# Will this change to a Trainium2 kernel pass its check?

The kernel runs 3 model parts in a row (f5, fnetb, gmlpl) on the 8 cores of one Trainium2 chip. It is written with Tile and Bass and kept as a source tree under src/, which a build step joins into one file. The check builds it, runs it in the instruction-level simulator with the race detector on, and compares the outputs with a reference. The source before the change passes.

## The change

~~~diff
--- a/src/fnetb/ffn.py
+++ b/src/fnetb/ffn.py
@@ -2,7 +2,7 @@
 from src.fnetb.config import HALF_D, KD, KF, MINE
 ALU, ACTF = mybir.AluOpType, mybir.ActivationFunctionType
 def up(nc, arena, s, f, consts, i, marks):
-    bias, hidden = (f.bu0, f.bu1)[i], []
+    bias, hidden = f.bu[i], []
     for g in range(4):
         out = arena.bank(2 + g, 3 * MINE)
         for c in range(3):
--- a/src/fnetb/layer.py
+++ b/src/fnetb/layer.py
@@ -2,10 +2,10 @@
 from src.common.warm import warm
 from src.fnetb import ffn, mix, norm1
 from src.fnetb.config import EPS, WARM_END, WARM_NORM
-def run(nc, arena, s, f, cols, consts, i):
+def run(nc, arena, s, f, cols, consts, i, stream):
     x, x_own = f.x[i], (f.xp, f.x2)[i]
     norm = Norm(nc, s, EPS, f.stats[:, :, :], f.mv[:, :], f.rstd[:, :], consts.minus_half[:, :])
-    turned = mix.over_tokens(nc, arena, s, f, x)
+    turned = mix.over_tokens(nc, arena, s, f, x, stream)
     read = mix.over_features(nc, arena, s, f, x_own, turned, norm)
     warm(nc, arena, consts, 2, WARM_NORM)
     marks, res = norm1.first_norm(nc, arena, s, f, cols, consts, i, norm)
@@ -13,7 +13,7 @@
     ffn.down(nc, arena, s, f, i, hidden, read, res)
     s.up("pe", warm(nc, arena, consts, 2, WARM_END[i]))
     s.keep(x[:, :, :], f.ct[:, :, :, :], f.uT[:, :, :], f.cosd[:, :, :], f.sind[:, :, :], x_own[:, :], f.xT[:, :, :], *f.up[i].all(), *f.down[i].all(),
-           (f.bu0, f.bu1)[i][:, :], f.hT[:, :, :], cols.cols[:, :], consts.all[:, :], consts.ones[:, :], *arena.banks(*range(8)), by="pe act dve")
-    s.keep(f.z[:, :], f.zn[:, :], f.res[:, :], f.stats[:, :, :], f.mv[:, :], f.rstd[:, :], f.nbias[:, :], (f.ga0, f.ga1)[i][:, :], (f.bab0, f.bab1)[i][:, :],
+           f.bu[i][:, :], f.hT[:, :, :], cols.cols[:, :], consts.all[:, :], consts.ones[:, :], *arena.banks(*range(8)), by="pe act dve")
+    s.keep(f.z[:, :], f.zn[:, :], f.res[:, :], f.stats[:, :, :], f.mv[:, :], f.rstd[:, :], f.nbias[:, :], f.ga[:, :], f.bab[:, :],
            consts.minus_half[:, :], by="act dve pool")
 
--- a/src/fnetb/loads.py
+++ b/src/fnetb/loads.py
@@ -9,9 +9,4 @@
 def weights(f, ins, i):
     table = [(dst[:, :, :], chunks(ins["fnetb_" + n])) for n, dst in (("cos_d", f.cosd), ("sin_d", f.sind))] if i == 0 else []
     return table + f.up[i].loads(ins[f"fnetb_w_m{i}up"]) + f.down[i].loads(ins[f"fnetb_w_m{i}down"])
-def vectors(f, ins, i):
-    names = {"ga": "g_a", "ba": "b_a", "gb": "g_b", "bb": "b_b"}
-    out = [(getattr(f, f"{v}{i}")[:, :], ins[f"fnetb_{n}{i}"].partition_broadcast(128)) for v, n in names.items()]
-    out.append((getattr(f, f"bd{i}")[:, :], ins[f"fnetb_b_m{i}down"].partition_broadcast(128)))
-    return out + [((f.bu0, f.bu1)[i][:, :], ins[f"fnetb_b_m{i}up"].unsqueeze(0))]
 
--- a/src/fnetb/mix.py
+++ b/src/fnetb/mix.py
@@ -1,13 +1,15 @@
 from concourse import mybir
 from src.fnetb.config import HALF_D, KD, MINE, SLOTS
 ALU = mybir.AluOpType
-def over_tokens(nc, arena, s, f, x):
+def over_tokens(nc, arena, s, f, x, stream):
     marks = []
     for k in range(KD):
         out = arena.bank(k, 2 * MINE)
         for j in range(SLOTS):
             last = nc.tensor.matmul(out, x[:, j, k * 128 : (k + 1) * 128], f.ct[:, j, :, :], start=j == 0, stop=j == SLOTS - 1)
         done = s.up("pe", last)
+        if k == 0:
+            stream.step(nc.tensor)
         if k % 2:
             s.wait(nc.vector, done)
             marks.append(s.up("dve", nc.vector.tensor_copy(f.uT[:, k, :], out)))
--- a/src/fnetb/norm1.py
+++ b/src/fnetb/norm1.py
@@ -23,8 +23,7 @@
             else:
                 s.wait(nc.scalar, turned)
                 marks.append(s.up("act", nc.scalar.activation(f.xT[:, k, :], src, ACTF.Identity, bias=b, scale=g)))
-    ga, bab = (f.ga0, f.ga1)[i], (f.bab0, f.bab1)[i]
     s.wait(nc.gpsimd, *scaled)
-    s.wait(nc.gpsimd, s.up("pool", nc.gpsimd.tensor_tensor(f.res[:, :], f.zn[:, :], ga[:, :], ALU.mult)))
-    return marks, s.up("pool", nc.gpsimd.tensor_tensor(f.res[:, :], f.res[:, :], bab[:, :], ALU.add))
+    s.wait(nc.gpsimd, s.up("pool", nc.gpsimd.tensor_tensor(f.res[:, :], f.zn[:, :], f.ga[:, :], ALU.mult)))
+    return marks, s.up("pool", nc.gpsimd.tensor_tensor(f.res[:, :], f.res[:, :], f.bab[:, :], ALU.add))
 
--- a/src/fnetb/norm2.py
+++ b/src/fnetb/norm2.py
@@ -2,23 +2,24 @@
 from src.common.norm import Norm
 from src.fnetb.config import EPS, HALF_D
 ALU = mybir.AluOpType
-def second_norm(nc, s, f, consts, i, out16):
+def second_norm(nc, s, f, consts, i, out16, stream):
     norm = Norm(nc, s, EPS, f.stats2[:, :, :], f.mv2[:, :], f.rstd2[:, :], consts.minus_half[:, :])
     for h in range(2):
         at = slice(h * HALF_D, (h + 1) * HALF_D)
         s.wait(nc.vector, s.up("dve", nc.vector.tensor_tensor(f.z[:, at], f.z[:, at], f.recv[h][:, :], ALU.add)))
         norm.part(h, f.z[:, at])
+        if h == 1:
+            stream.step(nc.vector)
     norm.finish()
-    gb, bb = (f.gb0, f.gb1)[i], (f.bb0, f.bb1)[i]
     s.wait(nc.vector, norm.ready)
     for h in range(2):
         at = slice(h * HALF_D, (h + 1) * HALF_D)
-        s.wait(nc.vector, s.up("dve", nc.vector.scalar_tensor_tensor(f.z[:, at], f.z[:, at], f.mv2[:, 0:1], gb[:, at], ALU.subtract, ALU.mult)))
-        last = s.up("dve", nc.vector.scalar_tensor_tensor(out16[:, at], f.z[:, at], f.rstd2[:, :], bb[:, at], ALU.mult, ALU.add), *((out16,) if i == 0 else ()))
-    s.keep(f.recv[0][:, :], f.recv[1][:, :], f.stats2[:, :, :], f.mv2[:, :], f.rstd2[:, :], consts.minus_half[:, :], f.z[:, :], gb[:, :], bb[:, :], by="dve pool")
+        s.wait(nc.vector, s.up("dve", nc.vector.scalar_tensor_tensor(f.z[:, at], f.z[:, at], f.mv2[:, 0:1], f.gb[:, at], ALU.subtract, ALU.mult)))
+        last = s.up("dve", nc.vector.scalar_tensor_tensor(out16[:, at], f.z[:, at], f.rstd2[:, :], f.bb[:, at], ALU.mult, ALU.add), *((out16,) if i == 0 else ()))
+    s.keep(f.recv[0][:, :], f.recv[1][:, :], f.stats2[:, :, :], f.mv2[:, :], f.rstd2[:, :], consts.minus_half[:, :], f.z[:, :], f.gb[:, :], f.bb[:, :], by="dve pool")
     if i == 0:
         s.wait(nc.gpsimd, last)
         s.wait(nc.gpsimd, s.up("pool", nc.gpsimd.tensor_scalar(f.x2[:, :], f.z[:, :], f.rstd2[:, :], None, ALU.mult)))
-        s.up("pool", nc.gpsimd.tensor_tensor(f.x2[:, :], f.x2[:, :], bb[:, :], ALU.add), f.x2[:, :])
+        s.up("pool", nc.gpsimd.tensor_tensor(f.x2[:, :], f.x2[:, :], f.bb[:, :], ALU.add), f.x2[:, :])
     return last
 
--- a/src/fnetb/plan.py
+++ b/src/fnetb/plan.py
@@ -11,16 +11,15 @@
         self.up = [Cols(arena, region, f"fn_up{i}", [128, KD, HALF_FF], 2) for i, region in enumerate((first, second))]
         self.down = [Rows(arena, region, f"fn_down{i}", [128, KF, D], 2) for i, region in enumerate((first, second))]
         lay(Region(*zones["fnet"]), ct_rows=([128, 2, SLOTS * 128], BF16), ct_turn=([128, 2, SLOTS, 128], BF16))
-        rows = {f"{v}{i}": ([128, D], BF16) for i in (0, 1) for v in ("ga", "ba", "gb", "bb", "bd")}
-        lay(Region(*zones["proj"]), **rows)
+        lay(Region(*zones["proj"]), rows=([1, 5 * D], BF16), ga=([128, D], BF16), gb=([128, D], BF16), bb=([128, D], BF16))
         lay(Region(*zones["act"]), x0=([128, SLOTS, D], BF16), uT=([128, KD, 2 * MINE], BF16), z=([128, D], F32), zn=([128, D], BF16),
             xT=([128, KD, MINE], BF16), hT=([128, KF, MINE], BF16), part0=([128, HALF_D], BF16), part1=([128, HALF_D], BF16),
             recv0=([128, HALF_D], BF16), recv1=([128, HALF_D], BF16), res=([128, D], F32))
-        lay(Region(*zones["front"]), bu0=([1, HALF_FF], BF16), bu1=([1, HALF_FF], BF16), x2=([128, D], F32), bab0=([128, D], F32), bab1=([128, D], F32),
+        lay(Region(*zones["front"]), bu0=([1, HALF_FF], BF16), bu1=([1, HALF_FF], BF16), x2=([128, D], F32), bab=([128, D], F32), spare=([128, D], F32),
             nx16=([128, D], BF16), xp=([128, D], BF16), x1=([128, SLOTS, D], BF16))
         lay(Region(*zones["small"]), stats=([128, 2, 6], F32), mv=([128, 2], F32), rstd=([128, 1], F32), nbias=([128, 1], F32),
             stats2=([128, 2, 6], F32), mv2=([128, 2], F32), rstd2=([128, 1], F32))
         self.ct = arena.place("fn_ct", zones["ct"][0], [128, SLOTS, 2, MINE], BF16)
-        self.x = (self.x0, self.x1)
+        self.x, self.bu = (self.x0, self.x1), (self.bu0, self.bu1)
         self.part, self.recv = (self.part0, self.part1), (self.recv0, self.recv1)
 
--- /dev/null
+++ b/src/fnetb/vectors.py
@@ -0,0 +1,21 @@
+from src.fnetb.config import D, HALF_D
+ROWS = ("g_a", "b_a", "b_down", "g_b", "b_b")
+def load(f, ins, i):
+    names = [f"fnetb_b_m{i}down" if r == "b_down" else f"fnetb_{r}{i}" for r in ROWS]
+    rows = [(f.rows[:, n * D : (n + 1) * D], ins[name].unsqueeze(0)) for n, name in enumerate(names)]
+    return rows + [(f.bu[i][:, :], ins[f"fnetb_b_m{i}up"].unsqueeze(0))]
+def spread(nc, arena, s, f, consts):
+    read = []
+    for n, (dst, parts) in enumerate(((f.ga, (0,)), (f.bab, (1, 2)), (f.gb, (3,)), (f.bb, (4,)))):
+        pair = 2 + 2 * (n % 2)
+        if n >= 2:
+            s.wait(nc.tensor, read[n - 2])
+        for h in range(2):
+            for part in parts:
+                at = part * D + h * HALF_D
+                last = nc.tensor.matmul(arena.bank(pair + h, HALF_D), consts.ones[0:1, :], f.rows[:, at : at + HALF_D], start=part == parts[0], stop=part == parts[-1])
+        s.wait(nc.scalar, s.up("pe", last))
+        src = arena.psum[pair // 2][:, :].rearrange("p (h c) -> p h c", h=2)[:, :, 0:HALF_D]
+        read.append(s.up("act", nc.scalar.copy(dst[:, :].rearrange("p (h c) -> p h c", h=2), src), dst[:, :]))
+    s.keep(f.rows[:, :], consts.ones[:, :], *arena.banks(2, 4), by="pe act")
+
--- a/src/schedule.py
+++ b/src/schedule.py
@@ -9,7 +9,7 @@
 from src.f5.config import BLOCK, CORES, D, FF, OWN
 from src.f5.plan import Buffers
 from src.fnetb import layer as fnet
-from src.fnetb import loads, norm2
+from src.fnetb import loads, norm2, vectors
 from src.fnetb.plan import Buffers as FnetBuffers
 from src.gmlpl import gate, total
 from src.gmlpl import norm as gm_norm
@@ -41,18 +41,16 @@
         at += n
 def blocks_of(out, rows, n):
     return [(out[256 * (n - 1 - k) : 256 * (n - k), :].rearrange("(c i) d -> c i d", i=BLOCK), rows[:, BLOCK * k : BLOCK * (k + 1), :]) for k in range(n)]
-def gmlp_loads(nc, stream, g, ins, pid):
+def gmlp_loads(stream, g, ins, me):
     w = ins["gmlpl_w_in0"]
-    nc.gpsimd.dma_start(out=g.w_v[:, :, :], in_=chunks(w[:, bass.ds(pid * MINE + 3072, MINE)]))
-    nc.gpsimd.dma_start(out=g.w_u[:, :, :], in_=chunks(w[:, bass.ds(pid * MINE, MINE)]))
-    nc.gpsimd.dma_start(out=g.bv[:, :], in_=ins["gmlpl_b_in0"][bass.ds(pid * MINE + 3072, MINE)].unsqueeze(0))
     wp = ins["gmlpl_w_pos0"].rearrange("(c u q) t -> u c q t", c=8, u=2)
     bp = ins["gmlpl_b_pos0"].rearrange("(c u q) o -> o u c q", c=8, u=2)
-    stream.load([(g.w_out[:, :, :], chunks(ins["gmlpl_w_out0"]))])
-    stream.load([(g.wp_rows[:, u, :], wp[u]) for u in range(2)])
-    stream.load([(g.bpos[:, u * 128 : (u + 1) * 128], bp[:, u]) for u in range(2)])
+    stream.together([(g.wp_rows[:, u, :], wp[u]) for u in range(2)])
+    stream.load([(g.w_v[:, :, :], chunks(w[:, bass.ds(me * MINE + 3072, MINE)])), (g.w_u[:, :, :], chunks(w[:, bass.ds(me * MINE, MINE)]))])
+    stream.load([(g.bv[:, :], ins["gmlpl_b_in0"][bass.ds(me * MINE + 3072, MINE)].unsqueeze(0))])
     stream.load([(dst[:, :], ins["gmlpl_" + n].partition_broadcast(128)) for n, dst in (("g_s0", g.gs), ("b_s0", g.bs))])
-    stream.load([(g.bout[:, :], ins["gmlpl_b_out0"].unsqueeze(0))])
+    stream.together([(g.bpos[:, u * 128 : (u + 1) * 128], bp[:, u]) for u in range(2)])
+    stream.load([(g.w_out[:, :, :], chunks(ins["gmlpl_w_out0"])), (g.bout[:, :], ins["gmlpl_b_out0"].unsqueeze(0))])
 def run(tc, ins, outs):
     nc = tc.nc
     ins = {k: v[(slice(None),) * len(v.shape)] for k, v in ins.items()}
@@ -70,8 +68,8 @@
     scratch = nc.dram_tensor("gate_rows", [48, 128], F32)
     y0 = nc.dram_tensor("y0_rows", [CORES, OWN, D], BF16)
     y1 = nc.dram_tensor("y1_rows", [CORES, 64, 768], BF16)
-    pid = nc.gpsimd.partition_id()
     me = nc.sync.partition_id()
+    weights = [loads.weights(f, ins, i) for i in range(2)]
     with tc.manual_schedule(engines=set(ORDERED)):
         first_loads(stream, b, f, early, cols, consts, ins, nc, me)
         with open_to(tc, b.mod[:, :, :]) as cc:
@@ -86,44 +84,49 @@
             f5_rows(stream, b, ins)
             modulate.gates(nc, b, scratch)
             stream.hold()
-            stream.load(b.w_down.loads(ins["f5_w_down"]) + loads.weights(f, ins, 0)[0:1])
+            stream.load(b.w_down.loads(ins["f5_w_down"]) + weights[0][0:1])
             with sections.open("attention", "pe act dve") as s:
                 attention.attend(nc, arena, b, consts, s)
             scatter_columns(cc, b.mixR, b.mixT)
         with open_to(tc, f.x0[:, :, :], f.xp[64:, :], y0[:, :, :], sems=3) as cc:
             with sections.open("tail", "pe act dve pool") as s:
                 tail.run(nc, arena, s, b, consts, stream)
+            stream.together(vectors.load(f, ins, 0))
             to_sibling(tc, cc, [(f.xp[64:, :], b.y[0:64, 0:768])], 1)
             share_tokens(cc, f.x0, b.y[0:64, 0:768], block=True)
             to_first(tc, cc, lambda r: y0[r, :, :], b.y[:, :], 2)
-        nc.gpsimd.tensor_copy(f.xp[0:64, :], b.y[0:64, 0:768])
-        stream.load(loads.weights(f, ins, 0)[1:4])
-        stream.load(loads.vectors(f, ins, 0))
-        stream.load(loads.weights(f, ins, 0)[4:])
-        nc.gpsimd.tensor_tensor(f.bab0[:, :], f.ba0[:, :], f.bd0[:, :], mybir.AluOpType.add)
-        stream.load(loads.weights(f, ins, 1))
-        stream.load(loads.vectors(f, ins, 1))
+        nc.vector.tensor_copy(f.xp[0:64, :], b.y[0:64, 0:768])
+        with sections.open("vectors0", "pe act") as s:
+            vectors.spread(nc, arena, s, f, consts)
+        stream.together(vectors.load(f, ins, 1)[:5])
+        stream.hold()
+        stream.load(weights[0][1:])
+        stream.hold(2)
+        stream.load(weights[1][0:1])
         for i in range(2):
             with open_to(tc, f.recv0[:, :], f.recv1[:, :], sems=2, tied=False) as cc:
                 with sections.open(f"fnet{i}", "pe act dve pool") as s:
-                    fnet.run(nc, arena, s, f, cols, consts, i)
+                    fnet.run(nc, arena, s, f, cols, consts, i, stream)
                 for h in range(2):
                     to_sibling(tc, cc, [(f.recv[h][0:64, :], f.part[h][64:, :]), (f.recv[h][64:, :], f.part[h][0:64, :])], h)
             if i == 0:
                 with open_to(tc, f.x1[:, :, :]) as cc:
                     with sections.open("between", "dve pool") as s:
-                        norm2.second_norm(nc, s, f, consts, 0, f.nx16[:, :])
+                        norm2.second_norm(nc, s, f, consts, 0, f.nx16[:, :], stream)
                     share_tokens(cc, f.x1, f.nx16[0:64, :])
-                nc.gpsimd.tensor_tensor(f.bab1[:, :], f.ba1[:, :], f.bd1[:, :], mybir.AluOpType.add)
-                gmlp_loads(nc, stream, g, ins, pid)
+                with sections.open("vectors1", "pe act") as s:
+                    vectors.spread(nc, arena, s, f, consts)
+                stream.hold()
+                stream.load(weights[1][1:])
+                gmlp_loads(stream, g, ins, me)
                 stored_by_first(tc, blocks_of(outs[0], y0, 3))
-                with sections.open("wpos", "pe dve pool") as s:
-                    gm_tables.token_weights(nc, arena, s, g, consts, 7)
         with open_to(tc, g.xall[:, :, :], y1[:, :, :], sems=2) as cc:
             with sections.open("own", "dve pool") as s:
-                gm_norm.own_rows(nc, s, g, consts, norm2.second_norm(nc, s, f, consts, 1, g.xcat[:, 0:768]))
+                gm_norm.own_rows(nc, s, g, consts, norm2.second_norm(nc, s, f, consts, 1, g.xcat[:, 0:768], stream))
             gather_halves(cc, g.xall, g.xn[:, :], block=True)
             to_first(tc, cc, lambda r: y1[r, :, :], g.xcat[0:64, 0:768], 1)
+        with sections.open("wpos", "pe dve pool") as s:
+            gm_tables.token_weights(nc, arena, s, g, consts, 7)
         with open_to(tc, g.vall[:, :, :]) as cc:
             with sections.open("project", "pe act dve") as s:
                 gm_project.run(nc, arena, s, g, cols, consts)
~~~

## Review

The diff adds stream.step, stream.together and stream.hold calls, moves the vector loads from broadcasts to rows, and places rows, ga, gb and bb in zones["proj"]. Which class defines step, hold and together, and where does src/ make use of the zones, of bu0 and bu1, and of the stream?

~~~text
$ grep -rnE 'def (step|hold|together|load|spread|keep|wait|up|bank|banks|place)\b|zones\[|zones =|stream\.|\bStream\b|stream =|bu0|bu1' src
src/gmlpl/plan.py:8:        lay(Region(behind, zones["ffn"][0] + zones["ffn"][1] - behind), w_v=([128, KD, MINE], BF16), w_u=([128, KD, MINE], BF16), w_out=([128, KF, D], BF16),
src/gmlpl/plan.py:11:        lay(Region(*zones["act"]), hT=([128, KD, T], BF16), v=([128, KT, MINE], BF16), vn=([128, KT, MINE], BF16), uT=([128, KF, T], BF16),
src/gmlpl/plan.py:13:        lay(Region(*zones["fnet"]), xcat=([128, D], BF16), xn=([ROWS, D], BF16), xall=([128, KT, D], BF16), recv0=([128, D], BF16), recv1=([128, D], BF16),
src/schedule.py:7:from src.common.stream import Stream, chunks
src/schedule.py:27:    stream.load([*consts.early(nc), x[0]])
src/schedule.py:28:    stream.together([early.load("cond", ins["f5_cond"][0, :]), early.load("b_mod", ins["f5_b_mod"])])
src/schedule.py:29:    stream.load([x[1]])
src/schedule.py:30:    stream.together(cs)
src/schedule.py:31:    stream.load([*b.w_mod.loads(ins["f5_w_mod"]), x[2]])
src/schedule.py:32:    stream.together([cols.load(name, ins[src]) for name, src in names] + [cols.load("b_u", ins["gmlpl_b_in0"][bass.ds(me * MINE, MINE)])])
src/schedule.py:33:    stream.together(loads.token_tables(f, ins, me, 2 * (me // 2) + (me + 1) % 2))
src/schedule.py:34:    stream.load([(dst[:, :, :], chunks(ins["f5_w_" + n])) for n, dst in (("q", b.wq), ("k", b.wk), ("v", b.wv))])
src/schedule.py:35:    stream.load([(b.bv[:, :], ins["f5_b_v"].partition_broadcast(128)), *consts.late(nc)])
src/schedule.py:36:    stream.together([(b.x_own[BLOCK * i : BLOCK * (i + 1), :], ins["f5_x"][bass.ds(me * BLOCK + 256 * (2 - i), BLOCK), :]) for i in range(3)])
src/schedule.py:40:        stream.load([(b.rows[:, at : at + n], ins["f5_" + w].unsqueeze(0))])
src/schedule.py:51:    stream.load([(g.w_out[:, :, :], chunks(ins["gmlpl_w_out0"]))])
src/schedule.py:52:    stream.load([(g.wp_rows[:, u, :], wp[u]) for u in range(2)])
src/schedule.py:53:    stream.load([(g.bpos[:, u * 128 : (u + 1) * 128], bp[:, u]) for u in range(2)])
src/schedule.py:54:    stream.load([(dst[:, :], ins["gmlpl_" + n].partition_broadcast(128)) for n, dst in (("g_s0", g.gs), ("b_s0", g.bs))])
src/schedule.py:55:    stream.load([(g.bout[:, :], ins["gmlpl_b_out0"].unsqueeze(0))])
src/schedule.py:69:    sections, stream = Sections(tc), Stream(tc)
src/schedule.py:82:            stream.hold()
src/schedule.py:83:            stream.load(b.w_o.loads(ins["f5_w_o"]) + b.w_up.loads(ins["f5_w_up"]))
src/schedule.py:88:            stream.hold()
src/schedule.py:89:            stream.load(b.w_down.loads(ins["f5_w_down"]) + loads.weights(f, ins, 0)[0:1])
src/schedule.py:100:        stream.load(loads.weights(f, ins, 0)[1:4])
src/schedule.py:101:        stream.load(loads.vectors(f, ins, 0))
src/schedule.py:102:        stream.load(loads.weights(f, ins, 0)[4:])
src/schedule.py:104:        stream.load(loads.weights(f, ins, 1))
src/schedule.py:105:        stream.load(loads.vectors(f, ins, 1))
src/common/section.py:6:    def up(self, line, ins, *final):
src/common/section.py:14:    def wait(self, engine, *marks):
src/common/section.py:18:    def keep(self, *tensors, by):
src/common/arena.py:23:    def place(self, name, at, shape, dtype=BF16):
src/common/arena.py:26:    def bank(self, b, cols=BANK, rows=128, at=0):
src/common/arena.py:32:    def banks(self, *numbers):
src/common/stream.py:2:class Stream:
src/common/stream.py:7:    def load(self, loads, queue=None):
src/common/stream.py:14:    def together(self, loads):
src/common/stream.py:21:    def step(self, engine):
(65 lines in all)
~~~

The grep placed the Stream methods in src/common/stream.py and keep, wait and up in src/common/section.py; the list stopped at 40 of 65 lines, so uses of bu0 and bu1 and most zone lines were not shown. What do load, together, step and hold(2) put on which queue, and how does an engine step release a hold?

~~~text
$ cat -n src/common/stream.py | sed -n '1,60p'
1	RING = 8
2	class Stream:
3	    def __init__(self, tc):
4	        self.tc, self.n = tc, 0
5	        self.ring = [tc.alloc_semaphore(f"load_{i}") for i in range(RING)]
6	        self.pace, self.steps = tc.alloc_semaphore("pace"), 0
7	    def load(self, loads, queue=None):
8	        queue = queue or self.tc.nc.sync
9	        for dst, src in loads:
10	            sem = self.ring[self.n % RING]
11	            with self.tc.tile_critical(name=f"load_{self.n}", done={(sem, 16): [dst.tensor.ap()]}):
12	                queue.dma_start(out=dst, in_=src).then_inc(sem, 16)
13	            self.n += 1
14	    def together(self, loads):
15	        sem = self.ring[self.n % RING]
16	        whole = {dst.tensor.name: dst.tensor.ap() for dst, _ in loads}
17	        with self.tc.tile_critical(name=f"load_{self.n}", done={(sem, 16 * len(loads)): list(whole.values())}):
18	            for dst, src in loads:
19	                self.tc.nc.sync.dma_start(out=dst, in_=src).then_inc(sem, 16)
20	        self.n += 1
21	    def step(self, engine):
22	        engine.nop().then_inc(self.pace, 1)
23	        self.steps += 1
24	    def hold(self, ahead=1):
25	        with self.tc.tile_critical(name=f"hold_{self.steps + ahead}", done={}):
26	            self.tc.nc.sync.wait_ge(self.pace, self.steps + ahead)
27	def chunks(w):
28	    return w.rearrange("(k p) n -> p k n", p=128)
~~~

The lines showed that load uses one of 8 ring semaphores per DMA on sync, together uses one for the whole group, and hold makes sync wait for pace at steps plus ahead. The diff has a hold before weights[0][1:] and a step inside section fnet0. Does a section wait for its inputs when it opens, or at the instruction that reads them?

~~~text
$ cat -n src/common/section.py | sed -n '1,60p'
1	from contextlib import contextmanager
2	LINES = ("pe", "act", "dve", "pool", "dma")
3	class Section:
4	    def __init__(self, sems):
5	        self.sems, self.count, self.done, self.kept = sems, dict.fromkeys(sems, 0), {}, []
6	    def up(self, line, ins, *final):
7	        step = 16 if line == "dma" else 1
8	        self.count[line] += step
9	        ins.then_inc(self.sems[line], step)
10	        mark = (self.sems[line], self.count[line])
11	        if final:
12	            self.done.setdefault(mark, []).extend(final)
13	        return mark
14	    def wait(self, engine, *marks):
15	        for mark in marks:
16	            if mark is not None:
17	                engine.wait_ge(*mark)
18	    def keep(self, *tensors, by):
19	        self.kept.append((tensors, by))
20	    def close(self):
21	        for line, n in self.count.items():
22	            if n:
23	                self.done.setdefault((self.sems[line], n), [])
24	        for tensors, by in self.kept:
25	            for line in by.split():
26	                self.done[(self.sems[line], self.count[line])].extend(tensors)
27	class Sections:
28	    def __init__(self, tc):
29	        self.tc, self.turn = tc, dict.fromkeys(LINES, 0)
30	        self.sems = {line: [tc.alloc_semaphore(f"{line}_{i}") for i in range(2)] for line in LINES}
31	    @contextmanager
32	    def open(self, name, lines):
33	        sems = {}
34	        for line in lines.split():
35	            sems[line] = self.sems[line][self.turn[line] % 2]
36	            self.turn[line] += 1
37	        s = Section(sems)
38	        with self.tc.tile_critical(name=name, done=s.done):
39	            yield s
40	            s.close()
~~~

The section lines leave the opening wait to tile_critical; a section waits inside on its own marks, and each line alternates between two semaphores by turn. New sections therefore shift the turns. Where do the docs say what tile_critical waits for at entry and how it handles reuse of a done semaphore?

~~~text
$ grep -rnE 'tile_critical|manual_schedule' docs
(library or docs, not printed)
~~~

The grep named the critical sections part of docs/trainium-docs/programming-models/02-tile.md at lines 118 to 176 and the manual schedule part from 184. What waits does a section with done= take at its entry?

~~~text
$ cat -n docs/trainium-docs/programming-models/02-tile.md | sed -n '116,194p'
(library or docs, not printed)
~~~

The docs lines tie the wait of a body instruction under done= to earlier work on its own tensors, but they also list wider waits, among them some at the entry. The diff's vectors.load(f, ins, 1)[:5] omits the last item, the bu1 load. Does ffn.up in src/fnetb/ffn.py read f.bu[i] for layer 1 too?

~~~text
$ cat -n src/fnetb/ffn.py | sed -n '1,60p'
1	from concourse import mybir
2	from src.fnetb.config import HALF_D, KD, KF, MINE
3	ALU, ACTF = mybir.AluOpType, mybir.ActivationFunctionType
4	def up(nc, arena, s, f, consts, i, marks):
5	    bias, hidden = (f.bu0, f.bu1)[i], []
6	    for g in range(4):
7	        out = arena.bank(2 + g, 3 * MINE)
8	        for c in range(3):
9	            j, dst = 3 * g + c, out[:, c * MINE : (c + 1) * MINE]
10	            for k in range(KD):
11	                if j == 0:
12	                    s.wait(nc.tensor, marks[k])
13	                nc.tensor.matmul(dst, f.up[i].at(k, j * 128, (j + 1) * 128), f.xT[:, k, :], start=k == 0, stop=False)
14	            last = nc.tensor.matmul(dst, bias[:, j * 128 : (j + 1) * 128], consts.ones[0:1, :], start=False, stop=True)
15	        s.wait(nc.scalar, s.up("pe", last))
16	        gelu = nc.scalar.activation(f.hT[:, 3 * g : 3 * g + 3, :], out.rearrange("p (c t) -> p c t", c=3), ACTF.Gelu_apprx_tanh)
17	        hidden.append(s.up("act", gelu))
18	    return hidden
19	def down(nc, arena, s, f, i, hidden, free, res):
20	    s.wait(nc.tensor, free)
21	    for h in range(2):
22	        at = slice(h * HALF_D, (h + 1) * HALF_D)
23	        out = arena.bank(6 + h, HALF_D)
24	        for j in range(KF):
25	            if h == 0 and j % 3 == 0:
26	                s.wait(nc.tensor, hidden[j // 3])
27	            last = nc.tensor.matmul(out, f.hT[:, j, :], f.down[i][j][:, at], start=j == 0, stop=j == KF - 1)
28	        s.wait(nc.scalar, s.up("pe", last))
29	        sent = s.up("act", nc.scalar.copy(f.part[h][:, :], out), f.part[h][:, :])
30	        s.wait(nc.vector, sent, res)
31	        s.up("dve", nc.vector.tensor_tensor(f.z[:, at], out, f.res[:, at], ALU.add))
~~~

The diff changes bu0 and bu1 into the tuple f.bu and cuts the row list for layer 1 to five items; the first grep was cut before it could show their uses. Where in src/ do bu0, bu1, the placement helper lay, rows, and the step, hold and zone lines of the f5 and fnetb parts stand?

~~~text
$ grep -rnE 'bu0|bu1|m[0-9i{}]*up\b|def lay|zones\[.(proj|front|ct)|\.step\(|\.hold\(|lay = |lay\(.*rows|\.rows\b|fn_\{|"proj"|"front"|def banks|psum' src
src/gmlpl/plan.py:5:        def lay(region, **tensors):
src/main.py:9:        spec[f"fnetb_w_m{i}up"], spec[f"fnetb_b_m{i}up"] = (None, half), (half,)
src/schedule.py:40:        stream.load([(b.rows[:, at : at + n], ins["f5_" + w].unsqueeze(0))])
src/schedule.py:78:            with sections.open("front", "pe act dve pool") as s:
src/schedule.py:82:            stream.hold()
src/schedule.py:88:            stream.hold()
src/common/arena.py:22:        self.psum = [nc.alloc_psum_tensor(f"banks{i}", [128, 2 * BANK], F32) for i in range(4)]
src/common/arena.py:28:        return self.psum[b // 2][:rows, at : at + cols]
src/common/arena.py:31:        return self.psum[b // 2][:, :].bitcast(BF16)[:rows, at : at + cols]
src/common/arena.py:32:    def banks(self, *numbers):
src/common/arena.py:33:        return [self.psum[i][:, :] for i in sorted({b // 2 for b in numbers})]
src/common/columns.py:8:        self.rows = arena.place(name + "_rows", region.take([128, 128], BF16), [n, 128], BF16)
src/common/columns.py:12:        return (self.rows[first : first + n, :], vector.rearrange("(k p) -> k p", p=128))
src/common/columns.py:15:        s.wait(nc.vector, s.up("pe", nc.tensor.transpose(out, self.rows[:, :], consts.eye[0 : self.n, 0 : self.n])))
src/common/columns.py:17:        s.keep(self.rows[:, :], self.cols[:, :], by="pe dve act")
src/fnetb/layer.py:16:           (f.bu0, f.bu1)[i][:, :], f.hT[:, :, :], cols.cols[:, :], consts.all[:, :], consts.ones[:, :], *arena.banks(*range(8)), by="pe act dve")
src/fnetb/plan.py:6:        def lay(region, **tensors):
src/fnetb/plan.py:13:        lay(Region(*zones["fnet"]), ct_rows=([128, 2, SLOTS * 128], BF16), ct_turn=([128, 2, SLOTS, 128], BF16))
src/fnetb/plan.py:15:        lay(Region(*zones["proj"]), **rows)
src/fnetb/plan.py:19:        lay(Region(*zones["front"]), bu0=([1, HALF_FF], BF16), bu1=([1, HALF_FF], BF16), x2=([128, D], F32), bab0=([128, D], F32), bab1=([128, D], F32),
src/fnetb/plan.py:23:        self.ct = arena.place("fn_ct", zones["ct"][0], [128, SLOTS, 2, MINE], BF16)
src/fnetb/ffn.py:5:    bias, hidden = (f.bu0, f.bu1)[i], []
src/fnetb/loads.py:11:    return table + f.up[i].loads(ins[f"fnetb_w_m{i}up"]) + f.down[i].loads(ins[f"fnetb_w_m{i}down"])
src/fnetb/loads.py:16:    return out + [((f.bu0, f.bu1)[i][:, :], ins[f"fnetb_b_m{i}up"].unsqueeze(0))]
src/f5/tail.py:12:    s.keep(b.mixR[:, :, :], *b.w_o.all(), *b.w_up.all(), *b.w_down.all(), b.rows[:, :], b.x1[:, :], b.xn1[:, :], b.h2T[:, :, :], b.hidT[:, :, :],
src/f5/project.py:12:    stream.step(nc.vector)
src/f5/plan.py:6:        def lay(region, **tensors):
src/f5/plan.py:14:        self.w_o = Rows(arena, Region(*zones["proj"]), "f5_w_o", [128, KD, D], 2)
src/f5/plan.py:15:        front = Region(*zones["front"])
src/f5/plan.py:25:        lay(Region(*zones["front"]), rows=([1, FF + 2 * D], BF16), x1=([OWN, D], F32), xn1=([OWN, D], BF16), h2T=([128, KD, OWN], BF16))
src/f5/ffn.py:16:            last = nc.tensor.matmul(dst, b.rows[:, f * 128 : (f + 1) * 128], consts.ones[0:1, 0:OWN], start=False, stop=True)
src/f5/ffn.py:22:    bias = b.rows[:, FF + D : FF + 2 * D]
src/f5/oproj.py:11:def gated(nc, s, out, psum, gate, add):
src/f5/oproj.py:12:    s.wait(nc.vector, s.up("dve", nc.vector.tensor_tensor(gate, psum, gate, ALU.mult)))
src/f5/oproj.py:19:        halves.append(s.up("pe", rows_times(nc, out, at, lambda k: b.mixR[:, k, :], lambda k: b.w_o[k], KD, b.rows[:, FF : FF + D], consts.ones)))
src/f5/oproj.py:21:            stream.step(nc.tensor)
~~~

src/fnetb/ffn.py line 14 reads bias for every j with no test on i, so layer 1 reads bu1, and src/f5/plan.py line 25 lays b.rows over the same front zone. The diff leaves no load of bu1. Does lib/ report a read of unwritten bytes, or of bytes another tensor wrote last, at build or in simulation?

~~~text
$ grep -rnE '[Uu]nwritten|[Uu]ninitiali[sz]ed|never (been )?written|not written|written by another|another tensor|stale read|before (it is|being) written' lib/concourse
(library or docs, not printed)
~~~

lib/concourse/bass_interp_rust.pyi lines 453 to 465 describe a read check, on by default, that raises on unwritten bytes or bytes of another tensor. The changed sync order could still block first. In src/schedule.py, which work stands around each hold and load, and in which order?

~~~text
$ cat -n src/schedule.py | sed -n '22,101p'
22	ZONES = dict(ffn=(0, 64 * K), fnet=(64 * K, 54 * K), proj=(118 * K, 16 * K), front=(134 * K, 49 * K), f5=(183 * K, 15 * K + 512), small=(198 * K + 512, 512), const=(199 * K, 5 * K), ct=(204 * K, 2 * K), act=(158 * K, 25 * K))
23	def first_loads(stream, b, f, early, cols, consts, ins, nc, me):
24	    x = [(dst, chunks(ins["f5_x"][256 * (2 - i) : 256 * (3 - i), :])) for i, dst in enumerate(b.x.all())]
25	    cs = [(b.cs[:, i, 2 * a : 2 * a + 2, :], chunks(ins["f5_" + n][256 * (2 - a) : 256 * (3 - a), :])) for i, n in enumerate(("cos", "sin")) for a in range(3)]
26	    names = [("b_q", "f5_b_q"), ("b_k", "f5_b_k")] + [(f"{v}_a{i}", f"fnetb_{v}_a{i}") for i in (0, 1) for v in "gb"] + [("g_g", "gmlpl_g_a0"), ("g_b", "gmlpl_b_a0")]
27	    stream.load([*consts.early(nc), x[0]])
28	    stream.together([early.load("cond", ins["f5_cond"][0, :]), early.load("b_mod", ins["f5_b_mod"])])
29	    stream.load([x[1]])
30	    stream.together(cs)
31	    stream.load([*b.w_mod.loads(ins["f5_w_mod"]), x[2]])
32	    stream.together([cols.load(name, ins[src]) for name, src in names] + [cols.load("b_u", ins["gmlpl_b_in0"][bass.ds(me * MINE, MINE)])])
33	    stream.together(loads.token_tables(f, ins, me, 2 * (me // 2) + (me + 1) % 2))
34	    stream.load([(dst[:, :, :], chunks(ins["f5_w_" + n])) for n, dst in (("q", b.wq), ("k", b.wk), ("v", b.wv))])
35	    stream.load([(b.bv[:, :], ins["f5_b_v"].partition_broadcast(128)), *consts.late(nc)])
36	    stream.together([(b.x_own[BLOCK * i : BLOCK * (i + 1), :], ins["f5_x"][bass.ds(me * BLOCK + 256 * (2 - i), BLOCK), :]) for i in range(3)])
37	def f5_rows(stream, b, ins):
38	    at = 0
39	    for w, n in (("b_up", FF), ("b_o", D), ("b_down", D)):
40	        stream.load([(b.rows[:, at : at + n], ins["f5_" + w].unsqueeze(0))])
41	        at += n
42	def blocks_of(out, rows, n):
43	    return [(out[256 * (n - 1 - k) : 256 * (n - k), :].rearrange("(c i) d -> c i d", i=BLOCK), rows[:, BLOCK * k : BLOCK * (k + 1), :]) for k in range(n)]
44	def gmlp_loads(nc, stream, g, ins, pid):
45	    w = ins["gmlpl_w_in0"]
46	    nc.gpsimd.dma_start(out=g.w_v[:, :, :], in_=chunks(w[:, bass.ds(pid * MINE + 3072, MINE)]))
47	    nc.gpsimd.dma_start(out=g.w_u[:, :, :], in_=chunks(w[:, bass.ds(pid * MINE, MINE)]))
48	    nc.gpsimd.dma_start(out=g.bv[:, :], in_=ins["gmlpl_b_in0"][bass.ds(pid * MINE + 3072, MINE)].unsqueeze(0))
49	    wp = ins["gmlpl_w_pos0"].rearrange("(c u q) t -> u c q t", c=8, u=2)
50	    bp = ins["gmlpl_b_pos0"].rearrange("(c u q) o -> o u c q", c=8, u=2)
51	    stream.load([(g.w_out[:, :, :], chunks(ins["gmlpl_w_out0"]))])
52	    stream.load([(g.wp_rows[:, u, :], wp[u]) for u in range(2)])
53	    stream.load([(g.bpos[:, u * 128 : (u + 1) * 128], bp[:, u]) for u in range(2)])
54	    stream.load([(dst[:, :], ins["gmlpl_" + n].partition_broadcast(128)) for n, dst in (("g_s0", g.gs), ("b_s0", g.bs))])
55	    stream.load([(g.bout[:, :], ins["gmlpl_b_out0"].unsqueeze(0))])
56	def run(tc, ins, outs):
57	    nc = tc.nc
58	    ins = {k: v[(slice(None),) * len(v.shape)] for k, v in ins.items()}
59	    outs = [v[:, :] for v in outs]
60	    arena = Arena(nc, 206 * K)
61	    const = Region(*ZONES["const"])
62	    consts = Consts(arena, const)
63	    early = Columns(arena, const, "early", [("cond", 8), ("b_mod", 6)])
64	    parts = [("b_q", 1), ("b_k", 1)] + [(f"{v}_a{i}", 6) for i in (0, 1) for v in "gb"]
65	    cols = Columns(arena, const, "vectors", parts + [("g_g", 8), ("g_b", 8), ("b_u", 3)])
66	    b = Buffers(arena, ZONES)
67	    f = FnetBuffers(arena, ZONES)
68	    g = GmlpBuffers(arena, ZONES, 36 * K)
69	    sections, stream = Sections(tc), Stream(tc)
70	    scratch = nc.dram_tensor("gate_rows", [48, 128], F32)
71	    y0 = nc.dram_tensor("y0_rows", [CORES, OWN, D], BF16)
72	    y1 = nc.dram_tensor("y1_rows", [CORES, 64, 768], BF16)
73	    pid = nc.gpsimd.partition_id()
74	    me = nc.sync.partition_id()
75	    with tc.manual_schedule(engines=set(ORDERED)):
76	        first_loads(stream, b, f, early, cols, consts, ins, nc, me)
77	        with open_to(tc, b.mod[:, :, :]) as cc:
78	            with sections.open("front", "pe act dve pool") as s:
79	                front.run(nc, arena, s, b, f, consts, early, cols)
80	            gather_columns(cc, b.mod, b.mod_own)
81	        with open_to(tc, b.mixR[:, :, :]) as cc:
82	            stream.hold()
83	            stream.load(b.w_o.loads(ins["f5_w_o"]) + b.w_up.loads(ins["f5_w_up"]))
84	            with sections.open("project", "pe act dve pool") as s:
85	                project.run(nc, arena, s, b, cols, consts, stream)
86	            f5_rows(stream, b, ins)
87	            modulate.gates(nc, b, scratch)
88	            stream.hold()
89	            stream.load(b.w_down.loads(ins["f5_w_down"]) + loads.weights(f, ins, 0)[0:1])
90	            with sections.open("attention", "pe act dve") as s:
91	                attention.attend(nc, arena, b, consts, s)
92	            scatter_columns(cc, b.mixR, b.mixT)
93	        with open_to(tc, f.x0[:, :, :], f.xp[64:, :], y0[:, :, :], sems=3) as cc:
94	            with sections.open("tail", "pe act dve pool") as s:
95	                tail.run(nc, arena, s, b, consts, stream)
96	            to_sibling(tc, cc, [(f.xp[64:, :], b.y[0:64, 0:768])], 1)
97	            share_tokens(cc, f.x0, b.y[0:64, 0:768], block=True)
98	            to_first(tc, cc, lambda r: y0[r, :, :], b.y[:, :], 2)
99	        nc.gpsimd.tensor_copy(f.xp[0:64, :], b.y[0:64, 0:768])
100	        stream.load(loads.weights(f, ins, 0)[1:4])
101	        stream.load(loads.vectors(f, ins, 0))
~~~

src/schedule.py lines 37 to 41 fill b.rows by f5_ loads before tail, and line 22 gives the front zone at 134 K for both plans. Steps still follow each hold in the lines read. Which widths do FF, HALF_FF and D have, and how do lay, take and place name tensors and assign offsets?

~~~text
$ grep -rnE '(^| )(FF|HALF_FF|D|MINE|KD|K)(, [A-Z_]+)* = |def take|def lay|class Region|arena\.place|self\.at|alloc_sbuf_tensor_at|stream\.step|lay\(|HALF_FF' src
src/gmlpl/config.py:1:T, D, FF = 256, 1024, 3072
src/gmlpl/config.py:2:MINE = FF // 8
src/gmlpl/config.py:3:KD, KF, KT = D // 128, MINE // 128, T // 128
src/gmlpl/plan.py:5:        def lay(region, **tensors):
src/gmlpl/plan.py:7:                setattr(self, name, arena.place("gm_" + name, region.take(shape, dtype), shape, dtype))
src/gmlpl/plan.py:8:        lay(Region(behind, zones["ffn"][0] + zones["ffn"][1] - behind), w_v=([128, KD, MINE], BF16), w_u=([128, KD, MINE], BF16), w_out=([128, KF, D], BF16),
src/gmlpl/plan.py:11:        lay(Region(*zones["act"]), hT=([128, KD, T], BF16), v=([128, KT, MINE], BF16), vn=([128, KT, MINE], BF16), uT=([128, KF, T], BF16),
src/gmlpl/plan.py:13:        lay(Region(*zones["fnet"]), xcat=([128, D], BF16), xn=([ROWS, D], BF16), xall=([128, KT, D], BF16), recv0=([128, D], BF16), recv1=([128, D], BF16),
src/schedule.py:21:K = 1024
src/common/arena.py:9:class Region:
src/common/arena.py:11:        self.at, self.end, self.next = at, at + size, at
src/common/arena.py:12:    def take(self, shape, dtype):
src/common/arena.py:25:        return self.nc.alloc_sbuf_tensor_at(name, list(shape), dtype, offset=self.base + at)
src/common/consts.py:21:        self.raw = arena.place("eye32", at([128, 128], F32), [128, 128], F32)
src/common/consts.py:22:        self.raw_rest = arena.place("tables32", at([128, WIDTH - 128], F32), [128, WIDTH - 128], F32)
src/common/consts.py:23:        self.all = arena.place("tables", at([128, WIDTH], BF16), [128, WIDTH], BF16)
src/common/consts.py:24:        self.ones = arena.place("ones", at([128, 128], BF16), [128, 128], BF16)
src/common/consts.py:25:        self.order = arena.place("order", at([128, 2], F32), [128, 2], F32)
src/common/consts.py:26:        self.index = arena.place("index", at([128, 256], F32), [128, 256], F32)
src/common/consts.py:27:        self.minus_half = arena.place("minus_half", at([128, 1], F32), [128, 1], F32)
src/common/columns.py:8:        self.rows = arena.place(name + "_rows", region.take([128, 128], BF16), [n, 128], BF16)
src/common/columns.py:9:        self.cols = arena.place(name + "_cols", region.take([128, n], F32), [128, n], F32)
src/common/pieces.py:7:        self.parts = [arena.place(f"{name}_{i}", region.take(shape, dtype), shape, dtype) for i in range(n)]
src/common/pieces.py:19:        self.parts = [arena.place(f"{name}_{i}", region.take(shape, dtype), shape, dtype) for i in range(n)]
src/fnetb/config.py:1:T, D, FF, LAYERS = 512, 768, 3072, 2
src/fnetb/config.py:2:MINE, HALF_FF = 128, FF // 2
src/fnetb/config.py:3:KD, KF, SLOTS = D // 128, HALF_FF // 128, T // MINE
src/fnetb/plan.py:3:from src.fnetb.config import D, HALF_D, HALF_FF, KD, KF, MINE, SLOTS
src/fnetb/plan.py:6:        def lay(region, **tensors):
src/fnetb/plan.py:8:                setattr(self, name, arena.place("fn_" + name, region.take(shape, dtype), shape, dtype))
src/fnetb/plan.py:10:        lay(first, cosd=([128, KD, D], BF16), sind=([128, KD, D], BF16))
src/fnetb/plan.py:11:        self.up = [Cols(arena, region, f"fn_up{i}", [128, KD, HALF_FF], 2) for i, region in enumerate((first, second))]
src/fnetb/plan.py:13:        lay(Region(*zones["fnet"]), ct_rows=([128, 2, SLOTS * 128], BF16), ct_turn=([128, 2, SLOTS, 128], BF16))
src/fnetb/plan.py:15:        lay(Region(*zones["proj"]), **rows)
src/fnetb/plan.py:16:        lay(Region(*zones["act"]), x0=([128, SLOTS, D], BF16), uT=([128, KD, 2 * MINE], BF16), z=([128, D], F32), zn=([128, D], BF16),
src/fnetb/plan.py:19:        lay(Region(*zones["front"]), bu0=([1, HALF_FF], BF16), bu1=([1, HALF_FF], BF16), x2=([128, D], F32), bab0=([128, D], F32), bab1=([128, D], F32),
src/fnetb/plan.py:21:        lay(Region(*zones["small"]), stats=([128, 2, 6], F32), mv=([128, 2], F32), rstd=([128, 1], F32), nbias=([128, 1], F32),
src/fnetb/plan.py:23:        self.ct = arena.place("fn_ct", zones["ct"][0], [128, SLOTS, 2, MINE], BF16)
src/f5/config.py:1:T, D, FF, HEADS, E = 768, 1024, 2048, 16, 64
src/f5/config.py:4:KD, KF, KT = D // 128, FF // 128, T // 128
(50 lines in all)
~~~

The grep gave f5 FF 2048 and D 1024, fnetb HALF_FF 1536, and the prefix fn_ in src/fnetb/plan.py line 8. It did not show how take advances or whether place shares bytes under another name. In src/common/arena.py, do bu1 and b.rows meet on the same bytes, and which banks does spread keep?

~~~text
$ cat -n src/common/arena.py | sed -n '1,40p'
1	from concourse import mybir
2	F32, BF16 = mybir.dt.float32, mybir.dt.bfloat16
3	BANK = 512
4	def nbytes(shape, dtype):
5	    n = 4 if dtype == F32 else 2
6	    for s in shape[1:]:
7	        n *= s
8	    return (n + 31) // 32 * 32
9	class Region:
10	    def __init__(self, at, size):
11	        self.at, self.end, self.next = at, at + size, at
12	    def take(self, shape, dtype):
13	        at = self.next
14	        self.next += nbytes(shape, dtype)
15	        assert self.next <= self.end, f"region overflows by {self.next - self.end} bytes"
16	        return at
17	class Arena:
18	    def __init__(self, nc, size):
19	        self.nc = nc
20	        block = nc.alloc_sbuf_tensor("arena", [128, size], mybir.dt.uint8)
21	        self.base, self.size = nc.lookup_mloc(block).addr, size
22	        self.psum = [nc.alloc_psum_tensor(f"banks{i}", [128, 2 * BANK], F32) for i in range(4)]
23	    def place(self, name, at, shape, dtype=BF16):
24	        assert 0 <= at and at + nbytes(shape, dtype) <= self.size, (name, at)
25	        return self.nc.alloc_sbuf_tensor_at(name, list(shape), dtype, offset=self.base + at)
26	    def bank(self, b, cols=BANK, rows=128, at=0):
27	        at += (b % 2) * BANK
28	        return self.psum[b // 2][:rows, at : at + cols]
29	    def bank16(self, b, cols=2 * BANK, rows=128, at=0):
30	        at += (b % 2) * 2 * BANK
31	        return self.psum[b // 2][:, :].bitcast(BF16)[:rows, at : at + cols]
32	    def banks(self, *numbers):
33	        return [self.psum[i][:, :] for i in sorted({b // 2 for b in numbers})]
~~~

arena.py lines 8 to 16 and 25 put fn_bu1 at 134 K plus 3072 bytes, inside f5 b.rows, and line 33 keeps the pair tensors that spread uses. One block remains to test: do the transfers to_sibling and share_tokens, which must reach recv and x1, issue on sync behind a hold, or on another engine?

~~~text
$ grep -rnE 'nc\.sync|gpsimd\.(dma|remote|replica|signal|wait)|def (to_sibling|share_tokens|to_first|stored_by_first|open_to|gather_halves)|ORDERED =|cc\.[a-z_]+\(' src
src/schedule.py:20:ORDERED = (mybir.EngineType.PE, mybir.EngineType.Activation, mybir.EngineType.DVE, mybir.EngineType.Pool, mybir.EngineType.SP)
src/schedule.py:46:    nc.gpsimd.dma_start(out=g.w_v[:, :, :], in_=chunks(w[:, bass.ds(pid * MINE + 3072, MINE)]))
src/schedule.py:47:    nc.gpsimd.dma_start(out=g.w_u[:, :, :], in_=chunks(w[:, bass.ds(pid * MINE, MINE)]))
src/schedule.py:48:    nc.gpsimd.dma_start(out=g.bv[:, :], in_=ins["gmlpl_b_in0"][bass.ds(pid * MINE + 3072, MINE)].unsqueeze(0))
src/schedule.py:74:    me = nc.sync.partition_id()
src/common/stream.py:8:        queue = queue or self.tc.nc.sync
src/common/stream.py:19:                self.tc.nc.sync.dma_start(out=dst, in_=src).then_inc(sem, 16)
src/common/stream.py:26:            self.tc.nc.sync.wait_ge(self.pace, self.steps + ahead)
src/common/exchange.py:7:def open_to(tc, *outs, sems=1, tied=True):
src/common/exchange.py:11:    inc = cc.remote_dma_broadcast_einops(every, mine, remote_sem=cc.sems[slot], **pattern)
src/common/exchange.py:12:    cc.wait_inc(cc.sems[slot], inc, acquire=[every], block_collective=block)
src/common/exchange.py:17:def share_tokens(cc, x, mine, slot=0, block=False):
src/common/exchange.py:19:def gather_halves(cc, every, mine, slot=0, block=False):
src/common/exchange.py:23:def to_sibling(tc, cc, moves, slot=0):
src/common/exchange.py:27:            cc.remote_dma(out, src, remote_sem=cc.sems[slot], pid=peer.peer_pid, routing_id=peer.peer_routing_id, dma_engine_mask=peer.peer_dma_mask)
src/common/exchange.py:29:    cc.wait_inc(cc.sems[slot], inc, acquire=[out for out, _ in moves])
src/common/exchange.py:30:def to_first(tc, cc, every, mine, slot=0):
src/common/exchange.py:34:        cc.remote_dma(every(rank), mine, remote_sem=cc.sems[slot], pid=peer.peer_pid, routing_id=peer.peer_routing_id, dma_engine_mask=peer.peer_dma_mask)
src/common/exchange.py:37:            cc.wait_inc(cc.sems[slot], sum(bin(p.peer_dma_mask).count("1") for p in peers), acquire=[every(r) for r in range(8)])
src/common/exchange.py:38:def stored_by_first(tc, moves):
src/common/exchange.py:42:                tc.nc.sync.dma_start(out=out, in_=src)
src/f5/modulate.py:26:    nc.sync.dma_start(out=scratch[:, :], in_=b.modT[:, :])
src/f5/modulate.py:29:        nc.sync.dma_start(out=b.gates[:, i, :], in_=row.partition_broadcast(b.gates.shape[0]))
~~~

The grep showed no direct use of nc.sync in exchange.py except line 42, the output stores; the transfers are cc.remote_dma_broadcast_einops (line 11) and cc.remote_dma (lines 27 and 34), whose issuing engine those lines do not name. The hold therefore stays a small open risk, weighed below the missing bu1 load. Does the check stop on the read of fn_bu1?

## Verdict

1. The change replaces broadcast vector loads by row loads plus vectors.spread, adds paced holds, and reloads f.rows for layer 1 with vectors.load(f, ins, 1)[:5].
2. Before: loads.vectors (src/fnetb/loads.py line 16) loaded bu0 and bu1 for both layers.
3. Now load returns five rows and then f.bu[i]. Layer 0 takes all six; [:5] drops the layer 1 bias, and no other line of the diff loads f.bu[1].
4. src/fnetb/ffn.py line 14 still multiplies bias for every j, and the diff sets bias to f.bu[i], so fnet1 reads fn_bu1.
5. Memory: fn_bu1 starts at 134 K + 1536 * 2 = 134 K + 3072 and ends at 134 K + 6144. f5 b.rows (src/f5/plan.py line 25) starts at 134 K with (2048 + 2 * 1024) * 2 = 8192 bytes, filled by src/schedule.py lines 37 to 41. The bytes read belong to another tensor; bass_interp_rust.pyi lines 453 to 465 say that this raises with the read check on, which is the default.
6. Of the holds that the change adds, the first is released by PE after k = 0 in fnet0, the second by DVE in second_norm. The load of cosd precedes the first of them. The engine of cc.remote_dma was not read, so a block there stays open but is unlikely.
7. Spread: arena.banks(2, 4) keeps both pair tensors used (arena.py line 33). The pace order across engines was not fully read and stays open, weighed low.

Forecast: bad read.

## The check

~~~text
tile_stack_f5_fnetb_gmlpl.py: 40 modules, 1305 lines
E   concourse.bass_interp.WorkerFailure: Worker process crashed during simulation: 1 (exit code 1), 2 (exit code 1), 3 (exit code 1), 4 (exit code 1), 5 (exit code 1), 6 (exit code 1), 7 (exit code 1), 8 (exit code 1)
E   Worker 1 raised RuntimeError: Attempt to read data for sbuf tensor timed_kernel/fn_bu1_190 (id: 103) accessed memory that's potentially conflicting with
E     - timed_kernel/f5_rows_139 (debug: Some(OpDebugInfo(OpDebugInfoData { op_name: None, tensorizer_id: None, filename: Some("tile_stack_f5_fnetb_gmlpl.py"), lineno: Some(28), bass_funcname: Some("common_arena__Arena.place"), kernel_name: Some("test_tile_stack_f5_fnetb_gmlpl:timed_kernel"), 
E    [len(self.mem_ids) = 150]
E   caused by RuntimeError: in instruction I-3119: OpDebugInfo(OpDebugInfoData { op_name: None, tensorizer_id: None, filename: Some("tile_stack_f5_fnetb_gmlpl.py"), lineno: Some(825), bass_funcname: Some("fnetb_ffn__up"), kernel_name: Some("test_tile_stack_f5_fnetb_gmlpl:timed_kernel"), 
E   (The other workers' errors are in this exception's `raised`, and on stderr.)
1 failed
~~~

## Finding the cause

The answer is yes: the run raised on fn_bu1, naming f5_rows as the conflicting tensor, in ffn.up at instruction I-3119. src/ now holds the change. Which exact line of src/schedule.py drops the layer 1 bias, and what stands between it and section fnet1?

~~~text
$ cat -n src/schedule.py | sed -n '84,135p'
84	            f5_rows(stream, b, ins)
85	            modulate.gates(nc, b, scratch)
86	            stream.hold()
87	            stream.load(b.w_down.loads(ins["f5_w_down"]) + weights[0][0:1])
88	            with sections.open("attention", "pe act dve") as s:
89	                attention.attend(nc, arena, b, consts, s)
90	            scatter_columns(cc, b.mixR, b.mixT)
91	        with open_to(tc, f.x0[:, :, :], f.xp[64:, :], y0[:, :, :], sems=3) as cc:
92	            with sections.open("tail", "pe act dve pool") as s:
93	                tail.run(nc, arena, s, b, consts, stream)
94	            stream.together(vectors.load(f, ins, 0))
95	            to_sibling(tc, cc, [(f.xp[64:, :], b.y[0:64, 0:768])], 1)
96	            share_tokens(cc, f.x0, b.y[0:64, 0:768], block=True)
97	            to_first(tc, cc, lambda r: y0[r, :, :], b.y[:, :], 2)
98	        nc.vector.tensor_copy(f.xp[0:64, :], b.y[0:64, 0:768])
99	        with sections.open("vectors0", "pe act") as s:
100	            vectors.spread(nc, arena, s, f, consts)
101	        stream.together(vectors.load(f, ins, 1)[:5])
102	        stream.hold()
103	        stream.load(weights[0][1:])
104	        stream.hold(2)
105	        stream.load(weights[1][0:1])
106	        for i in range(2):
107	            with open_to(tc, f.recv0[:, :], f.recv1[:, :], sems=2, tied=False) as cc:
108	                with sections.open(f"fnet{i}", "pe act dve pool") as s:
109	                    fnet.run(nc, arena, s, f, cols, consts, i, stream)
110	                for h in range(2):
111	                    to_sibling(tc, cc, [(f.recv[h][0:64, :], f.part[h][64:, :]), (f.recv[h][64:, :], f.part[h][0:64, :])], h)
112	            if i == 0:
113	                with open_to(tc, f.x1[:, :, :]) as cc:
114	                    with sections.open("between", "dve pool") as s:
115	                        norm2.second_norm(nc, s, f, consts, 0, f.nx16[:, :], stream)
116	                    share_tokens(cc, f.x1, f.nx16[0:64, :])
117	                with sections.open("vectors1", "pe act") as s:
118	                    vectors.spread(nc, arena, s, f, consts)
119	                stream.hold()
120	                stream.load(weights[1][1:])
121	                gmlp_loads(stream, g, ins, me)
122	                stored_by_first(tc, blocks_of(outs[0], y0, 3))
123	        with open_to(tc, g.xall[:, :, :], y1[:, :, :], sems=2) as cc:
124	            with sections.open("own", "dve pool") as s:
125	                gm_norm.own_rows(nc, s, g, consts, norm2.second_norm(nc, s, f, consts, 1, g.xcat[:, 0:768], stream))
126	            gather_halves(cc, g.xall, g.xn[:, :], block=True)
127	            to_first(tc, cc, lambda r: y1[r, :, :], g.xcat[0:64, 0:768], 1)
128	        with sections.open("wpos", "pe dve pool") as s:
129	            gm_tables.token_weights(nc, arena, s, g, consts, 7)
130	        with open_to(tc, g.vall[:, :, :]) as cc:
131	            with sections.open("project", "pe act dve") as s:
132	                gm_project.run(nc, arena, s, g, cols, consts)
133	            gather_columns(cc, g.vall, g.vst)
134	        with open_to(tc, g.recv0[:, :], g.recv1[:, :], sems=2) as cc:
135	            with sections.open("gate", "pe act dve pool") as s:
~~~

The slice in the layer 1 row load is the suspect, since the diff shows the bias as the last item of vectors.load. Which lines of the changed src/ name f.bu, bu1, or vectors.load, so that the list of loads and readers of the layer 1 bias is complete?

~~~text
$ grep -rnE 'f\.bu\b|bu0|bu1|vectors\.load|b_m\{i\}up' src
src/main.py:9:        spec[f"fnetb_w_m{i}up"], spec[f"fnetb_b_m{i}up"] = (None, half), (half,)
src/schedule.py:94:            stream.together(vectors.load(f, ins, 0))
src/schedule.py:101:        stream.together(vectors.load(f, ins, 1)[:5])
src/fnetb/layer.py:16:           f.bu[i][:, :], f.hT[:, :, :], cols.cols[:, :], consts.all[:, :], consts.ones[:, :], *arena.banks(*range(8)), by="pe act dve")
src/fnetb/plan.py:18:        lay(Region(*zones["front"]), bu0=([1, HALF_FF], BF16), bu1=([1, HALF_FF], BF16), x2=([128, D], F32), bab=([128, D], F32), spare=([128, D], F32),
src/fnetb/plan.py:23:        self.x, self.bu = (self.x0, self.x1), (self.bu0, self.bu1)
src/fnetb/vectors.py:6:    return rows + [(f.bu[i][:, :], ins[f"fnetb_b_m{i}up"].unsqueeze(0))]
src/fnetb/ffn.py:5:    bias, hidden = f.bu[i], []
~~~

The lines answer it: src/schedule.py line 101 holds the slice, it occurs once, and line 94 loads layer 0 with no slice; the grep over src/ shows vectors.load at these two lines, and vectors.py line 6 as the load of f.bu[i]. Does the kernel pass once line 101 keeps the sixth item?

The message names a read of fn_bu1 that meets bytes last written through f5_rows, in ffn.up. src/fnetb/vectors.py line 6 returns five rows and then the load of f.bu[i]. src/schedule.py line 94 takes all six items for layer 0, but line 101 cuts layer 1 to [:5], and the grep over src/ shows no other load of f.bu[1]. src/fnetb/ffn.py line 5 selects f.bu[i], so fnet1 multiplies a bias that no DMA filled. fn_bu1 covers bytes 3072 to 6144 of the front zone; f5 b.rows covers bytes 0 to 8192 there and was filled by f5_rows. The slice on line 101 of the change set it off, after the change had removed loads.vectors.

~~~diff
--- a/src/schedule.py
+++ b/src/schedule.py
@@ -98,7 +98,7 @@
         nc.vector.tensor_copy(f.xp[0:64, :], b.y[0:64, 0:768])
         with sections.open("vectors0", "pe act") as s:
             vectors.spread(nc, arena, s, f, consts)
-        stream.together(vectors.load(f, ins, 1)[:5])
+        stream.together(vectors.load(f, ins, 1))
         stream.hold()
         stream.load(weights[0][1:])
         stream.hold(2)
~~~

The read of fn_bu1 should find bytes written by its own DMA, and fnet1 should wait for the six increments of that group. The group stands ahead of the first hold, so no new block should arise. The kernel will likely pass; later sections have not run yet.

~~~text
tile_stack_f5_fnetb_gmlpl.py: 40 modules, 1305 lines
Relative error of output 0 in the simulator: 2.446e-03
Relative error of output 1 in the simulator: 4.562e-03
Relative error of output 2 in the simulator: 6.102e-03
1 passed
~~~

## Why

The change removed loads.vectors, which loaded bu0 and bu1, and put vectors.load in its place. That function returns five rows and then, at src/fnetb/vectors.py line 6, the load of f.bu[i]. Line 101 of src/schedule.py cut the layer 1 list to [:5], so no DMA filled fn_bu1, while ffn.up still multiplied f.bu[1]. fn_bu1 covers bytes 3072 to 6144 of the front zone, within the 8192 bytes of b.rows that f5_rows had loaded. Worker 1 raised on reading fn_bu1 in ffn.up, and the message named f5_rows. Removing only the slice gave a pass, so the two runs isolate it.

In these runs, the read of the layer 1 up bias failed when its load was dropped, and it held where each layer's bias was loaded into its own tensor.

Read before the verdict: src/common/stream.py:1-60, src/common/section.py:1-60, docs/trainium-docs/programming-models/02-tile.md:116-194, src/fnetb/ffn.py:1-60, src/schedule.py:22-101, src/common/arena.py:1-40.
